# Will this change to a Trainium2 kernel pass its check?

The kernel runs 3 model parts in a row (electra, cnx2, lstm) on the 8 cores of one Trainium2 chip. It is written with Tile and Bass and kept as a source tree under src/, which a build step joins into one file. The check builds it, runs it in the instruction-level simulator with the race detector on, and compares the outputs with a reference. The source before the change passes.

## The change

~~~diff
--- a/src/lstm/config.py
+++ b/src/lstm/config.py
@@ -18,7 +18,7 @@
     "lstm_w_mdown": (None, SPLIT),
     "lstm_b_mdown": (SPLIT,),
 }
-CHUNKS = ((0, 4), (4, 4), (8, 3), (11, 1))
+CHUNKS = ((0, 4), (4, 4), (8, 2), (10, 2))
 BANKS = {"prepare": (5, 6), "gates": (0, 1), "proj": (2, 3), "flip": (4,), "up": (5,), "down": (6,)}
 def slot(kt):
     j, t = divmod(kt, 3)
--- a/src/lstm/tail.py
+++ b/src/lstm/tail.py
@@ -50,11 +50,7 @@
     yield
     for m in range(HT):
         up(env, i, m)
-        if n > 32:
-            env.exchange.gather(t("hall")[:, :, m, :], t("hid")[:, m, :], "R p n -> S p R n")
-            yield
-    if n == 32:
-        env.exchange.gather(t("hall")[:], t("hid")[:], "R p m n -> S p R m n")
+        env.exchange.gather(t("hall")[:, :, m, :], t("hid")[:, m, :], "R p n -> S p R n")
         yield
     ys = env.arena.turn(BANKS["down"], [n, OWN], name="ldown")
     bias_row(env, ys[:], n, env.tile("l_bdown")[:])
--- a/src/schedule.py
+++ b/src/schedule.py
@@ -46,7 +46,7 @@
     y1 = env.dram["y1"] = env.nc.dram_tensor("y1_rows", [384, 768], BF16)
     y2 = env.dram["y2"] = env.nc.dram_tensor("y2_rows", [384, 1536], BF16)
     names = ["l_xin", "l_trail", "l_rows", *(f"l_{t}_{i}" for i in range(len(CHUNKS)) for t in ("all_stats", "hin", "hall"))]
-    env.exchange.open(3 + STEPS + 1 + sum(4 if steps == 1 else 6 for _, steps in CHUNKS), [env.tile(n)[:] for n in names] + [env.dram["y0"][:, :], y1[:, :], y2[:, :]], stream="lstm")
+    env.exchange.open(3 + STEPS + 1 + 6 * len(CHUNKS), [env.tile(n)[:] for n in names] + [env.dram["y0"][:, :], y1[:, :], y2[:, :]], stream="lstm")
 def next_round(env):
     env.exchange.close()
     open_second_round(env)
~~~

## Review

Nothing has been printed yet beyond the change itself, which alters CHUNKS, the gather of hid in src/lstm/tail.py and a round count in src/schedule.py. What does the whole of src/lstm/tail.py do per chunk, and which tiles does it gather?

~~~text
$ cat -n src/lstm/tail.py | sed -n '1,80p'
1	from src.common.env import ACT, ALU
2	from src.common.norms import inverse_root
3	from src.common.pipeline import accumulate
4	from src.common.transposes import flip
5	from src.common.vectors import column
6	from src.lstm.config import BANKS, CHUNKS, EPS, HT, KT, OWN, SEQ, slot
7	from src.lstm.plan import HID
8	def tiles(env, i):
9	    return lambda name: env.tile(f"l_{name}_{i}")
10	def bias_row(env, ps, n, bias):
11	    env.nc.tensor.matmul(ps, lhsT=env.tile("ones")[0:1, :n], rhs=bias, start=True, stop=False)
12	class Projection:
13	    def __init__(self, env):
14	        self.env, self.ps = env, None
15	    def step(self, i):
16	        env, nc = self.env, self.env.nc
17	        first, steps = next(c for c in CHUNKS if c[0] <= i < sum(c))
18	        if i == first:
19	            self.ps = env.arena.turn(BANKS["proj"], [steps * SEQ, OWN], name="proj")
20	        out = self.ps[(i - first) * SEQ : (i - first + 1) * SEQ, :]
21	        bias_row(env, out, SEQ, env.tile("l_bo")[:])
22	        for kt in range(KT):
23	            q, b = slot(kt)
24	            nc.tensor.matmul(out, lhsT=env.tile("l_trail")[:, i + 1, q, b, :], rhs=env.tile("l_wo")[:, kt, :], start=False, stop=kt == KT - 1)
25	def up(env, i, m):
26	    nc, t, n, w, cols = env.nc, tiles(env, i), CHUNKS[i][1] * SEQ, env.tile("l_up"), env.tile("l_hid_cols")
27	    ps = env.arena.turn(BANKS["up"], [128, n], name="lup")
28	    pairs = [(w[:, kt, m * 128 : (m + 1) * 128], t("hin")[:, kt, :]) for kt in range(KT)]
29	    relu = lambda: nc.scalar.activation(t("hid")[:, m, :], ps[:], ACT.Relu, bias=column(env, "l_hid", HID, "lstm_b_mup")[:, m : m + 1])
30	    with env.pipes["side"].section(f"up_{i}_{m}") as s:
31	        full = s.fill(ps, accumulate(ps[:], pairs), [w, t("hin")])
32	        s.run("scalar", relu, [t("hid"), cols], [full], empties=[ps])
33	def tail(env, i, ps):
34	    nc, t, (first, steps) = env.nc, tiles(env, i), CHUNKS[i]
35	    n, rows = steps * SEQ, slice(first * SEQ, (first + steps) * SEQ)
36	    nc.vector.tensor_tensor(t("z")[:], ps[:], t("res")[:], ALU.add)
37	    nc.vector.bn_stats(t("stats")[:], t("z")[:])
38	    env.exchange.gather(t("all_stats")[:], t("stats")[:], "R p c -> S p R c")
39	    yield
40	    small, zn, znT, out = t("small"), t("zn"), t("znT"), t("hin")
41	    nc.vector.bn_aggr(small[:, 0:2], t("all_stats")[:].rearrange("p r c -> p (r c)"))
42	    inverse_root(env, small[:, 2:3], small[:, 1:2], EPS)
43	    nc.vector.tensor_scalar(zn[:], t("z")[:], small[:, 0:1], small[:, 2:3], op0=ALU.subtract, op1=ALU.mult)
44	    nc.vector.tensor_tensor(zn[:], zn[:], env.tile("l_g")[:n, :], ALU.mult)
45	    nc.vector.tensor_tensor(t("znb")[:], zn[:], env.tile("l_b")[:n, :], ALU.add)
46	    flip(env, znT[:, 0:1, :], [t("znb")[:, 0:128]], BANKS["flip"], nc.vector.tensor_copy)
47	    flip(env, znT[0:64, 1:2, :], [t("znb")[:, 128:192]], BANKS["flip"], nc.vector.tensor_copy)
48	    pairs = [(out[:, 0:8, :], znT[:, 0, :]), (out[:, 8:12, :], znT[0:64, 1, :])]
49	    env.exchange.send(pairs, out[:], repeat="R (b u) n -> S (R u) b n", sizes={"u": 16})
50	    yield
51	    for m in range(HT):
52	        up(env, i, m)
53	        if n > 32:
54	            env.exchange.gather(t("hall")[:, :, m, :], t("hid")[:, m, :], "R p n -> S p R n")
55	            yield
56	    if n == 32:
57	        env.exchange.gather(t("hall")[:], t("hid")[:], "R p m n -> S p R m n")
58	        yield
59	    ys = env.arena.turn(BANKS["down"], [n, OWN], name="ldown")
60	    bias_row(env, ys[:], n, env.tile("l_bdown")[:])
61	    for m in range(HT):
62	        for r in range(8):
63	            nc.tensor.matmul(ys[:], lhsT=t("hall")[:, r, m, :], rhs=env.tile("l_down")[:, HT * r + m, :], start=False, stop=(m, r) == (HT - 1, 7))
64	        if m < HT - 1:
65	            yield
66	    nc.vector.tensor_tensor(t("y")[:], ys[:], t("z")[:], ALU.add)
67	    if i == len(CHUNKS) - 1:
68	        env.exchange.gather(env.tile("l_rows")[:], t("y")[:], "R p c -> S p R c")
69	        nc.sync.dma_start(out=env.outs[2][rows, :].rearrange("p (r c) -> p r c", r=8), in_=env.tile("l_rows")[:])
70	        return
71	    every = env.dram["y2"]
72	    env.exchange.gather(every[rows, :].rearrange("p (r c) -> p r c", r=8), t("y")[:], "R p c -> S p R c")
73	    yield
74	    nc.sync.dma_start(out=env.outs[2][rows, :], in_=every[rows, :])
~~~

tail.py showed that each chunk gathers all_stats, sends hin, gathers hall and then y, and that the old single-step chunk gathered hall once for all m. Hazards so far: the round count, the moment at which each generator is advanced, and tile sizes. How does src/schedule.py advance the tails and open the rounds?

~~~text
$ cat -n src/schedule.py | sed -n '1,80p'
1	from src.cnx2 import chain as c_chain
2	from src.cnx2 import load as c_load
3	from src.cnx2 import mlp as c_mlp
4	from src.cnx2.config import PIECES, SHARDS as C_SHARDS
5	from src.cnx2.plan import PLAN as C_PLAN, STAGES as C_STAGES
6	from src.common import consts
7	from src.common.arena import Arena
8	from src.common.env import BF16
9	from src.common.exchange import Exchange
10	from src.common.pipeline import Pipeline
11	from src.common.stream import LIMIT, Stream
12	from src.common.warm import warm
13	from src.common.weave import Side
14	from src.electra import chain as e_chain
15	from src.electra import load as e_load
16	from src.electra import project as e_project
17	from src.electra.config import SHARDS as E_SHARDS
18	from src.electra.plan import PLAN as E_PLAN
19	from src.lstm import chain as l_chain
20	from src.lstm import load as l_load
21	from src.lstm import recur as l_recur
22	from src.lstm.config import CHUNKS, SHARDS as L_SHARDS, STEPS
23	from src.lstm.plan import PLAN as L_PLAN, STAGES as L_STAGES
24	SHARDS = E_SHARDS | C_SHARDS | L_SHARDS
25	ORDER = ["start", "c_load", "e_project", "e_attend_a", "e_rows_a", *C_STAGES, *L_STAGES, "end"]
26	PLAN = consts.PLAN | E_PLAN | C_PLAN | L_PLAN
27	LATE = {"e_attend_b": "c_up_0", "e_rows_b": "c_emit", "e_emit_a": "c_fold_1", "e_emit_b": "l_recur", "c_emit_": "l_recur"}
28	def settle(plan):
29	    early = {"e_attend_b": "e_rows_a", "e_rows_b": "e_rows_a", "e_emit_a": "c_conv_0", "e_emit_b": "c_conv_0", "c_emit": "c_fold_1"}
30	    return {name: (shape, dtype, early.get(first, first), LATE.get(last, last)) for name, (shape, dtype, first, last) in plan.items()}
31	def plan_loads(env):
32	    ll = l_load.loads(env)
33	    small, now = e_load.loads(env)
34	    env.stream.vectors(small + c_load.vector_loads(env))
35	    env.stream.vectors_later = {"e_got_a": ll["small"]}
36	    env.stream.load(now)
37	    rest = c_load.loads(env, 0) + c_load.loads(env, 1) + ll["in"] + ll["back"] + ll["out"] + ll["up"] + ll["down"]
38	    sizes = {"e_got_a": 3.6, "c_edges": 1.2, "c_hall_0_2": 0.6, "c_sizes_0": 0.5, "c_got_0_2": 1.3, "c_hall_1_2": 0.6, "c_sizes_1": 0.5, "c_got_1_2": 0.7}
39	    env.stream.plan({key: (mb * 1e6, LIMIT) for key, mb in sizes.items()} | {"l_xin": (0, 300_000)}, rest)
40	def open_first_round(env):
41	    y0 = env.dram["y0"] = env.nc.dram_tensor("y0_rows", [640, 512], BF16)
42	    names = ["e_got_a", "c_edges", "e_got_b", "c_sizes_0", "c_sizes_1"]
43	    names += [f"c_{t}_{b}_{p}" for t in ("hall", "got") for b in range(2) for p in range(len(PIECES))]
44	    env.exchange.open(3 + 2 * (2 * len(PIECES) + 1) + 1, [env.tile(n)[:] for n in names] + [y0[:, :]])
45	def open_second_round(env):
46	    y1 = env.dram["y1"] = env.nc.dram_tensor("y1_rows", [384, 768], BF16)
47	    y2 = env.dram["y2"] = env.nc.dram_tensor("y2_rows", [384, 1536], BF16)
48	    names = ["l_xin", "l_trail", "l_rows", *(f"l_{t}_{i}" for i in range(len(CHUNKS)) for t in ("all_stats", "hin", "hall"))]
49	    env.exchange.open(3 + STEPS + 1 + sum(4 if steps == 1 else 6 for _, steps in CHUNKS), [env.tile(n)[:] for n in names] + [env.dram["y0"][:, :], y1[:, :], y2[:, :]], stream="lstm")
50	def next_round(env):
51	    env.exchange.close()
52	    open_second_round(env)
53	    l_recur.share_first(env)
54	def run(env, stack):
55	    nc, tc = env.nc, env.tc
56	    env.arena = Arena(tc, stack, settle(PLAN), ORDER)
57	    print("SBUF bytes per partition:", env.arena.used)
58	    env.exchange, env.stream, env.side = Exchange(env), Stream(env), Side()
59	    env.next_round = lambda: next_round(env)
60	    env.pipes = {name: Pipeline(env, name) for name in ("chain", "side")}
61	    with tc.manual_schedule():
62	        e_load.first(env)
63	        consts.make(env)
64	        warm(env, 11)
65	        env.ranks = {"sync": nc.sync.partition_id(), "vector": nc.vector.partition_id(), "gpsimd": nc.gpsimd.partition_id()}
66	        e_project.set_ones(env)
67	        c_load.edges(env)
68	        c_mlp.clear_edges(env)
69	        l_load.clear_pads(env)
70	        open_first_round(env)
71	        plan_loads(env)
72	        e_chain.run(env)
73	        c_chain.run(env)
74	        env.side.add("lstm prepare", l_load.prepare(env))
75	        l_chain.run(env)
76	        env.exchange.close()
~~~

schedule.py showed the count passed to exchange.open: the change replaces 4 or 6 per chunk by 6 per chunk. In what order does src/lstm/chain.py run recurrence steps and tails?

~~~text
$ cat -n src/lstm/chain.py | sed -n '1,60p'
1	from src.cnx2 import emit
2	from src.common.warm import warm
3	from src.electra import emit as e_emit
4	from src.electra.config import SECOND
5	from src.lstm import recur, tail
6	from src.lstm.config import CHUNKS, STEPS
7	def run(env):
8	    side, projection = env.side, tail.Projection(env)
9	    emit.hand_over(env)
10	    side.finish("electra b")
11	    env.stream.advance("l_xin")
12	    side.finish("lstm prepare")
13	    side.add("cnx2 emit", emit.emit(env))
14	    side.add("electra emit b", e_emit.emit(env, SECOND))
15	    side.add("unpack", emit.unpack(env))
16	    warm(env, 6)
17	    side.go("unpack")
18	    names = [f"tail {c}" for c in range(len(CHUNKS))]
19	    ps = recur.drive(env, 0)
20	    for i in range(STEPS):
21	        recur.step(env, i, ps)
22	        side.go("unpack", 1)
23	        if i + 1 < STEPS:
24	            ps = recur.drive(env, i + 1)
25	        if i > 0:
26	            projection.step(i - 1)
27	            for c, (first, steps) in enumerate(CHUNKS):
28	                if first + steps == i:
29	                    side.add(names[c], tail.tail(env, c, projection.ps))
30	        if i in (0, 1, 2, 3):
31	            side.go("cnx2 emit" if i < 2 else "electra emit b")
32	        warm(env, 1 if any(n in side.stages for n in names) else 6)
33	        side.share(names, 2)
34	    warm(env, 6)
35	    projection.step(STEPS - 1)
36	    side.add(names[-1], tail.tail(env, len(CHUNKS) - 1, projection.ps))
37	    side.race()
~~~

tail.py makes its gathers and sends through env.exchange, and schedule.py opens and closes the rounds on it; its code has not been printed. How does src/common/exchange.py use the count given to open, and what do gather, send and close wait on and clear?

~~~text
$ cat -n src/common/exchange.py | sed -n '1,80p'
1	from contextlib import ExitStack
2	from src.common.env import GROUPS
3	class Exchange:
4	    def __init__(self, env):
5	        self.env, self.stack, self.round, self.taken = env, None, None, 0
6	    def open(self, sems, landings, stream=None):
7	        self.stack, self.taken = ExitStack(), 0
8	        self.round = self.stack.enter_context(self.env.tc.collective(replica_groups=GROUPS, shared_outs=landings, sems=sems, stream=stream))
9	    def close(self):
10	        assert self.taken == len(self.round.sems), (self.taken, len(self.round.sems))
11	        self.stack.close()
12	        self.round = None
13	    def send(self, pairs, landing, **pattern):
14	        sem, total = self.round.sems[self.taken], 0
15	        self.taken += 1
16	        for out, in_ in pairs:
17	            total += self.round.remote_dma_broadcast_einops(out, in_, remote_sem=sem, **pattern)
18	        self.round.wait_inc(sem, total, acquire=[landing])
19	    def gather(self, out, in_, pattern, landing=None, **how):
20	        self.send([(out, in_)], out if landing is None else landing, repeat=pattern, **how)
21	    def scatter(self, out, in_, pattern, landing=None, **how):
22	        self.send([(out, in_)], out if landing is None else landing, rearrange=pattern, **how)
~~~

The diff showed CHUNKS and BANKS in src/lstm/config.py but not HT, SEQ or STEPS. What values do HT, KT, SEQ, STEPS and OWN have there?

~~~text
$ cat -n src/lstm/config.py | sed -n '1,40p'
1	D, GATES, SEQ, STEPS, OWN = 1536, 4, 32, 12, 192
2	GROUPS, WIDE, SLIM = 4, 48, 16
3	KT = 12
4	XK = 6
5	HIDDEN, MINE = 3072, 384
6	HT = MINE // 128
7	EPS = 1e-5
8	SPLIT = ("core_a", "core_b", "hbm")
9	SHARDS = {
10	    "lstm_h0": (None, SPLIT),
11	    "lstm_c0": (None, SPLIT),
12	    "lstm_w_o": (None, SPLIT),
13	    "lstm_b_o": (SPLIT,),
14	    "lstm_g_m": (SPLIT,),
15	    "lstm_b_m": (SPLIT,),
16	    "lstm_w_mup": (None, SPLIT),
17	    "lstm_b_mup": (SPLIT,),
18	    "lstm_w_mdown": (None, SPLIT),
19	    "lstm_b_mdown": (SPLIT,),
20	}
21	CHUNKS = ((0, 4), (4, 4), (8, 3), (11, 1))
22	BANKS = {"prepare": (5, 6), "gates": (0, 1), "proj": (2, 3), "flip": (4,), "up": (5,), "down": (6,)}
23	def slot(kt):
24	    j, t = divmod(kt, 3)
25	    return (2 * j + t, 0) if t < 2 else (2 * j, 1)
~~~

chain.py adds a middle tail when first plus steps equals i, so the tail of chunk 2 is now added at i = 10, not 11, and the last tail is still added after the loop; HT is 384 over 128. Open hazards: semaphore pool, PSUM banks, SBUF layout, queue order. tail.py also showed that CHUNKS sizes the projection bank. How does turn in src/common/arena.py hand out PSUM banks?

~~~text
$ cat -n src/common/arena.py | sed -n '1,80p'
1	import concourse.bass as bass
2	from src.common.env import BF16, F32
3	SBUF_BYTES = 207 * 1024
4	BANK_BYTES = 2048
5	BANKS = 8
6	SIZE = {BF16: 2, F32: 4}
7	def width(shape, dtype):
8	    n = SIZE[dtype]
9	    for d in shape[1:]:
10	        n *= d
11	    return -(-n // 32) * 32
12	def lay_out(plan, order):
13	    at = {stage: i for i, stage in enumerate(order)}
14	    placed, offsets = [], {}
15	    for name, (shape, dtype, first, last) in sorted(plan.items(), key=lambda kv: (-width(*kv[1][:2]), kv[0])):
16	        a, b, w = at[first], at[last], width(shape, dtype)
17	        assert a <= b, name
18	        busy = sorted((lo, hi) for lo, hi, c, d in placed if not (d < a or b < c))
19	        spot = 0
20	        for lo, hi in busy:
21	            if spot + w <= lo:
22	                break
23	            spot = max(spot, hi)
24	        offsets[name] = spot
25	        placed.append((spot, spot + w, a, b))
26	        assert spot + w <= SBUF_BYTES, f"{name}: SBUF is full at {spot + w}"
27	    return offsets, max(hi for _, hi, _, _ in placed)
28	class Arena:
29	    def __init__(self, tc, stack, plan, order):
30	        self.plan, self.tiles, self.lasting = plan, {}, {}
31	        self.offsets, self.used = lay_out(plan, order)
32	        self.sbuf = stack.enter_context(tc.tile_pool(name="arena", bufs=1))
33	        self.psum = stack.enter_context(tc.tile_pool(name="banks", bufs=1, space=bass.MemoryType.PSUM))
34	        self.turns = {}
35	    def tile(self, name):
36	        if name not in self.tiles:
37	            shape, dtype, _, _ = self.plan[name]
38	            self.tiles[name] = self.sbuf.tile(list(shape), dtype, name=name, tag=name, offset=self.offsets[name])
39	        return self.tiles[name]
40	    def bank(self, at, shape, dtype=F32, name="bank"):
41	        assert at * BANK_BYTES + width(shape, dtype) <= BANKS * BANK_BYTES
42	        return self.psum.tile(list(shape), dtype, name=f"{name}_{at}", tag=f"{name}_{at}_{self.count()}", offset=at * BANK_BYTES)
43	    def fixed(self, key, at, shape, dtype=F32):
44	        if key not in self.lasting:
45	            self.lasting[key] = self.bank(at, shape, dtype, name=key)
46	        return self.lasting[key]
47	    def count(self):
48	        self.turns["n"] = self.turns.get("n", 0) + 1
49	        return self.turns["n"]
50	    def turn(self, banks, shape, dtype=F32, name="turn"):
51	        k = self.turns[banks] = self.turns.get(banks, -1) + 1
52	        return self.bank(banks[k % len(banks)], shape, dtype, name)
~~~

chain.py calls side.share with the tail names and 2 in each recurrence step and side.race at the end, which decide when each tail's sends and waits are issued. How do share, race, go and add in src/common/weave.py advance the generators?

~~~text
$ cat -n src/common/weave.py | sed -n '1,80p'
1	DONE = object()
2	def run_all(stage):
3	    for _ in stage:
4	        pass
5	class Side:
6	    def __init__(self):
7	        self.stages = {}
8	    def add(self, name, stage):
9	        assert name not in self.stages, name
10	        self.stages[name] = stage
11	    def go(self, name, quanta=1):
12	        for _ in range(quanta):
13	            if name not in self.stages:
14	                return
15	            if next(self.stages[name], DONE) is DONE:
16	                del self.stages[name]
17	    def finish(self, *names):
18	        for name in names:
19	            while name in self.stages:
20	                self.go(name)
21	    def share(self, names, quanta):
22	        for name in names:
23	            while quanta and name in self.stages:
24	                self.go(name)
25	                quanta -= 1
26	    def race(self):
27	        while self.stages:
28	            for name in reversed([*self.stages]):
29	                self.go(name)
~~~

weave.py and tail.py give the hazard: after the change tails 2 and 3 both need six advances to reach line 59, so race may open two ldown tiles on bank 6 before either finishes line 66. arena.py line 42 gives each bank tile its own tag and the offset of its bank, in a pool of one buffer, so two tiles may share bytes. Which documents name the rule for explicit offsets, older tiles on the same bytes, and use after their release?

~~~text
$ grep -rnE 'offset=N|explicit offset|`offset|same bytes|older tile|pool\.tile\(.*offset|bytes of' docs
(library or docs, not printed)
~~~

The grep in docs pointed to 02-tile.md lines 29 to 69, which say that tiles with offsets may overlap and that Tile adds waits on the first write. What do lines 40 to 70 say of a later use of the older tile and of waits that can never end?

~~~text
$ cat -n docs/trainium-docs/programming-models/02-tile.md | sed -n '24,72p'
(library or docs, not printed)
~~~

schedule.py line 61 opens the manual schedule. Which other lines of 02-tile.md name a deadlock, a manual schedule, or the freeing of a slot after the last use?

~~~text
$ grep -rnE '[Dd]eadlock|manual_schedule|last use|frees? |never freed|collective\(|sems=' docs/trainium-docs/programming-models/02-tile.md
(library or docs, not printed)
~~~

02-tile.md line 184 says that in a manual schedule without engines=, as here, each engine keeps the written order while Tile adds the data waits, and line 206 gives the deadlock rule. Do lines 184 to 210 hold any exception for PSUM tiles with offsets or for open matmul groups?

~~~text
$ cat -n docs/trainium-docs/programming-models/02-tile.md | sed -n '180,212p'
(library or docs, not printed)
~~~

Docs lines 184 to 208 gave no exception for PSUM. The total pool of free semaphores was not shown, nor SBUF room, nor the encoding of the 64-column blocks that chunks 2 and 3 now send; these stay open. The two interleaved ldown tiles on bank 6 weigh most. Does the build of the changed kernel stop there?

## Verdict

1. Chunks 2 and 3 become two steps each, and the last tail loses its single hall gather. With HT = 384/128 = 3 it yields once for stats, once for hin and three times for hall, so ldown opens on its sixth advance, not its fourth.
2. Bank 6 is the one entry of BANKS["down"]; ldown lives from tail.py line 59 to line 66, across two yields at line 65.
3. Tail 2 is added at i = 10 but has no advance before race: share gives 2 x 8 = 16 advances for i = 4 to 11, tail 0 takes 9, tail 1 takes 7. Tail 1 closes its ldown in race round 1.
4. Before: tail 3 held bank 6 in rounds 4 to 6 and ran ahead of tail 2 (weave.py line 28), which opened in round 6 after tail 3 ended.
5. Now: tail 3 opens in round 6 and ends in round 8; tail 2 opens in round 6 as well. Its bias_row must wait for the last use of tail 3's ldown (02-tile.md line 48), but the matmuls of rounds 7 and 8 stand behind it on the tensor queue (line 184). Tail 3's last use, the vector add of tail.py line 66, needs those matmuls, so the waits close a cycle.
6. Projection banks: tail 1 reads bank 3 at i = 8, before the turn at i = 11; closed. Count: 3 + 12 + 1 + 24 matches the sends, 6 per tail; closed. SBUF placement, free semaphores and the 64-column encoding remain open, weighed lower.

Forecast: deadlock.

## The check

~~~text
tile_stack_electra_cnx2_lstm.py: 37 modules, 1341 lines
E   concourse.bass_interp.DeadlockException: Deadlock detected!
E   Tile ldown_6_3871 (needed by I-3872, InstMatmult from src/lstm/tail.py:11) is waiting for a slot of tag 'ldown_6_145' of pool 'banks' (bufs=1); live tiles on the bytes of that tag's free slots: ldown_6_3861.
E   If tiles on the same bytes must be live at the same time, give one of them other bytes, for example with offset= or a larger ring window.
Core 0 deadlocked waiting for tile slot ldown_6_3871 (space=PSUM, bytes=262144, tag=Some("ldown_6_145_banks_98")) in I-3872
(cores stuck: [0]; every core's waits and its program are in check.log)
1 failed
~~~

## Finding the cause

The build refused tile ldown_6_3871 behind live ldown_6_3861 on bank 6, confirming the interleaving of tails 2 and 3. Which bank tuples do the lines of src/ name, and does another user already turn (2, 6)?

~~~text
$ grep -rnE 'BANKS = |PROJECT = |JUNK_BANK =|\([0-7], ?[0-7]\)|banks|"flip"' src
src/electra/config.py:16:    banks: dict
src/electra/config.py:23:FIRST = Part("a", 256, 48, 0, "chain", dict(scores=(0, 2), keys=(4, 5, 6), mix=(0, 1), row=4, flip=(2, 3), out=4, sums=(2, 3), up=(0, 1, 2, 3), down=4))
src/electra/config.py:24:SECOND = Part("b", 0, 32, 384, "side", dict(scores=(5,), keys=(5, 6), mix=(5, 6), row=5, flip=(5, 6), out=5, sums=(6, 6), up=(5, 6), down=5))
src/electra/config.py:28:PROJECT = {"flip": (0, 1, 2), "qk": (3, 4), "v": 5, "vectors": (5, 6)}
src/electra/project.py:11:        flip(env, xT[:, :, t * 128 : (t + 1) * 128], [x[:, t, k * 128 : (k + 1) * 128] for k in range(K)], PROJECT["flip"], copy)
src/electra/rows.py:13:    got, norm = t("got")[:].rearrange("p h e -> p (h e)"), ColumnNorm(env, f"e_n1_{part.name}", part.banks["sums"], chan(env, "g_a"), EPS)
src/electra/rows.py:14:    flip(env, t("mixT")[:], [got[:, k * 128 : (k + 1) * 128] for k in range(K)], part.banks["flip"], nc.vector.tensor_copy)
src/electra/rows.py:15:    ps = env.arena.bank(part.banks["out"], [128, K, n], name="out")
src/electra/rows.py:31:    ps = env.arena.turn(part.banks["up"], [128, GROUP, n], name="up")
src/electra/rows.py:45:    ps, last = env.arena.bank(part.banks["down"], [128, K, n], name="down"), (KH - 1, K - 1)
src/electra/rows.py:48:            nc.tensor.matmul(ps[:, c, :], lhsT=down[:, k, c * 128 : (c + 1) * 128], rhs=t("hid")[:, k, :], start=(k, c) == (0, 0), stop=(k, c) == last)
src/electra/rows.py:51:    norm = ColumnNorm(env, f"e_n2_{part.name}", part.banks["sums"], chan(env, "g_m"), EPS)
src/electra/attend.py:7:        ps = env.arena.turn(part.banks["scores"], [128, 2, 512], name="scores")
src/electra/attend.py:14:    row = env.arena.bank(part.banks["row"], [1, part.tiles, 128], name="maxrow")
src/electra/attend.py:22:        ps = env.arena.turn(part.banks["keys"], [128, part.cols], name="keys")
src/electra/attend.py:31:        ps = env.arena.turn(part.banks["mix"], [n, 4, 65], name="mix")
src/electra/load.py:24:    out += [("e_wo", t("e_wo")[:, k : k + 2], wide["w_o"][:, k : k + 2]) for k in (0, 2)]
src/electra/emit.py:11:    flip(env, y[:].rearrange("p (k c) -> p k c", c=128), [yT[:, k, :] for k in range(K)], (5, 6), nc.scalar.copy)
src/cnx2/config.py:15:PIECES = [(0, 1), (2, 3), (4, 5)]
src/cnx2/config.py:16:BANKS = {"prepare": (5, 6), "piece": (0, 1, 2), "sums": (3, 4), "up": (0, 1, 2), "total": 3, "down": (0, 1, 2, 3, 4)}
src/cnx2/mlp.py:30:    for at in (slice(0, 2), slice(2, 3)):
src/cnx2/mlp.py:52:        banks = [env.arena.turn(BANKS["down"], [128, n], name="down") for _ in piece]
src/cnx2/mlp.py:54:            for c, ps in zip(piece, banks):
src/cnx2/emit.py:14:    flip(env, rows[:].rearrange("p (k c) -> p k c", c=128), [y[:, k, :] for k in range(CT)], (5, 6), nc.scalar.copy)
src/common/warm.py:2:JUNK_BANK = 7
src/common/arena.py:5:BANKS = 8
src/common/arena.py:33:        self.psum = stack.enter_context(tc.tile_pool(name="banks", bufs=1, space=bass.MemoryType.PSUM))
src/common/arena.py:50:    def turn(self, banks, shape, dtype=F32, name="turn"):
src/common/arena.py:51:        k = self.turns[banks] = self.turns.get(banks, -1) + 1
src/common/arena.py:52:        return self.bank(banks[k % len(banks)], shape, dtype, name)
src/common/transposes.py:2:def flip(env, out, blocks, banks, copy, rows=None):
src/common/transposes.py:5:    ps = env.arena.turn(banks, [width, len(blocks), n + n % 2], BF16, name="flip")
src/common/vectors.py:17:def turn(env, name, banks):
src/common/vectors.py:20:    flip(env, bf[:], blocks, banks, env.nc.vector.tensor_copy)
src/common/vectors.py:30:def add_through(env, out, w, bias, banks):
src/common/vectors.py:32:    ps = env.arena.turn(banks, [128, tiles], name="bias")
src/common/norms.py:26:    banks: tuple
src/common/norms.py:38:                self.mean = self.env.arena.turn(self.banks, [128, n], name="mean")
src/common/norms.py:47:        v = env.arena.turn(self.banks, [n, 1], name="var")
src/common/norms.py:55:        self.rstd = env.arena.turn(self.banks, [128, n], name="rstd")
(44 lines in all)
~~~

chain.py lines 30 and 31 advance electra emit b at i = 2 and 3, before the first tail is added at i = 4. Which PSUM banks and yields does src/electra/emit.py use, and can a bank stay held across a yield?

~~~text
$ cat -n src/electra/emit.py | sed -n '1,30p'
1	from src.cnx2.config import HALO
2	from src.common.transposes import flip
3	from src.electra.config import K
4	def hand_over(env, part):
5	    nc, edge, yT = env.nc, env.tile("e_edge"), env.tile(f"e_yT_{part.name}")
6	    nc.vector.tensor_copy(edge[:, 0], yT[:, :, part.each - HALO :])
7	    nc.vector.tensor_copy(edge[:, 1], yT[:, :, :HALO])
8	    env.exchange.gather(env.tile("c_edges")[:, 1:9], edge[:].rearrange("p e k c -> p (e k c)"), "R p c -> S p R c")
9	def emit(env, part):
10	    nc, y, yT, every = env.nc, env.tile(f"e_y_{part.name}"), env.tile(f"e_yT_{part.name}"), env.dram["y0"]
11	    flip(env, y[:].rearrange("p (k c) -> p k c", c=128), [yT[:, k, :] for k in range(K)], (5, 6), nc.scalar.copy)
12	    rows = slice(part.row, part.row + part.cols)
13	    env.exchange.gather(every[rows, :], y[:], "R p c -> S (R p) c")
14	    yield
15	    nc.sync.dma_start(out=env.outs[0][rows, :], in_=every[rows, :])
16	    yield
~~~

The refusal named I-3872 from tail.py line 11 as the waiting matmul. Which lines of check.log list the waits and show the live tile ldown_6_3861 together with the matmuls queued behind I-3872?

~~~text
$ grep -rnE 'ldown_6_38|I-3872|SBUF bytes' check.log
3:Core 0, ins I-3873, InstMatmult from src/lstm/tail.py:59 deadlocked waiting for instruction I-3872, InstMatmult from src/lstm/tail.py:11 to start in instruction I-3873
80:Core 0, ins I-3924, BassTilePoolBoundary (release boundary of pool banks) from src/main.py:7 deadlocked waiting for instruction I-3872, InstMatmult from src/lstm/tail.py:11 to complete in instruction I-3924
124:Core 0, ins I-3925, BassTilePoolBoundary (release boundary of pool arena) from src/main.py:7 deadlocked waiting for instruction I-3872, InstMatmult from src/lstm/tail.py:11 to complete in instruction I-3925
148:Core 0, ins I-4330, BassTileRelease from test_sim_stack_electra_cnx2_lstm.py::865 deadlocked waiting for instruction I-3872, InstMatmult from src/lstm/tail.py:11 to complete in instruction I-4330
149:Core 0, ins I-4365, BassTileRelease from test_sim_stack_electra_cnx2_lstm.py::865 deadlocked waiting for instruction I-3872, InstMatmult from src/lstm/tail.py:11 to complete in instruction I-4365
240:Core 0 deadlocked waiting for tile slot ldown_6_3871 (space=PSUM, bytes=262144, tag=Some("ldown_6_145_banks_98")) in instruction I-3872
1078:E   Tile ldown_6_3871 (needed by I-3872, InstMatmult from src/lstm/tail.py:11) is waiting for a slot of tag 'ldown_6_145' of pool 'banks' (bufs=1); live tiles on the bytes of that tag's free slots: ldown_6_3861.
~~~

check.log line 1078 names I-3872, the bias matmul of tail.py line 11, as waiting behind live ldown_6_3861. emit.py flips into banks 5 and 6 and no printed tuple is (2, 6). Does a second bank for down let both tails accumulate, and do the outputs match?

The message names ldown_6_3871, whose bias matmul at tail.py line 11 waits on bank 6 behind ldown_6_3861. The changed CHUNKS line makes chunk 3 two steps long, and the tail.py hunk gathers hall once per m for it, so tails 2 and 3 both reach line 59 on their sixth advance. Side.race (weave.py lines 26 to 29) runs tail 3 first: it opens ldown on bank 6 and yields at line 65 with two thirds of its matmuls left. Tail 2 then takes the same bank, since BANKS["down"] holds 6 alone. Tail 3's last use of it, the vector add at line 66, needs matmuls that stand later on the tensor queue. Before the change tail 3 opened in round 4 and closed in round 6, ahead of tail 2.

~~~diff
--- a/src/lstm/config.py
+++ b/src/lstm/config.py
@@ -19,7 +19,7 @@
     "lstm_b_mdown": (SPLIT,),
 }
 CHUNKS = ((0, 4), (4, 4), (8, 2), (10, 2))
-BANKS = {"prepare": (5, 6), "gates": (0, 1), "proj": (2, 3), "flip": (4,), "up": (5,), "down": (6,)}
+BANKS = {"prepare": (5, 6), "gates": (0, 1), "proj": (2, 3), "flip": (4,), "up": (5,), "down": (2, 6)}
 def slot(kt):
     j, t = divmod(kt, 3)
     return (2 * j + t, 0) if t < 2 else (2 * j, 1)
~~~

The check likely passes. Tail 0 takes bank 2 at i = 6, between projections 0 and 2; tail 1 takes bank 6 at i = 11. In race round 6 tail 3 takes bank 2 and tail 2 takes bank 6, after projection 2 is read in round 1 and tail 1 has ended.

~~~text
tile_stack_electra_cnx2_lstm.py: 37 modules, 1341 lines
E   concourse.bass_interp.DeadlockException: Deadlock detected!
E   Tile ldown_2_3035 (needed by I-3036, InstMatmult from src/lstm/tail.py:11) is waiting for a slot of tag 'ldown_2_121' of pool 'banks' (bufs=1); live tiles on the bytes of that tag's free slots: proj_2_2854.
E   If tiles on the same bytes must be live at the same time, give one of them other bytes, for example with offset= or a larger ring window.
Core 0 deadlocked waiting for tile slot ldown_2_3035 (space=PSUM, bytes=262144, tag=Some("ldown_2_121_banks_98")) in I-3036
(cores stuck: [0]; every core's waits and its program are in check.log)
1 failed
~~~

The result did not show success: ldown_2_3035 waits behind proj_2_2854. FIRST in electra/config.py also turns the tuple (2, 3), so Arena.turn likely started the projections on bank 3. Which proj, flip and ldown tiles on which banks does check.log show?

~~~text
$ grep -rnE 'out=\[sym_ap\((proj|ldown|flip)_[0-9]+_[0-9]+\)|slot_key.*tile_name|ldown_2_3035|proj_[0-9]_[0-9]+' check.log
5369:Core 0 deadlocked waiting for tile slot ldown_2_3035 (space=PSUM, bytes=262144, tag=Some("ldown_2_121_banks_98")) in instruction I-3036
6207:E   Tile ldown_2_3035 (needed by I-3036, InstMatmult from src/lstm/tail.py:11) is waiting for a slot of tag 'ldown_2_121' of pool 'banks' (bufs=1); live tiles on the bytes of that tag's free slots: proj_2_2854.
~~~

A bank used for flips may be a steadier second bank for ldown than one of the projection pair, whose parity follows other users. Does flip in src/common/transposes.py fill and empty its bank without a yield, so that bank 4 is free between advances?

~~~text
$ grep -rnE . src/common/transposes.py
1:from src.common.env import BF16
2:def flip(env, out, blocks, banks, copy, rows=None):
3:    nc = env.nc
4:    n, width = blocks[0].shape
5:    ps = env.arena.turn(banks, [width, len(blocks), n + n % 2], BF16, name="flip")
6:    for k, block in enumerate(blocks):
7:        nc.tensor.transpose(ps[:, k, :n], block, env.tile("ident")[:n, :n])
8:    copy(out, ps[:, :, :n])
~~~

The earlier list of banks was cut at 40 of 44 lines, so users of bank 4 in src/lstm were not all shown. Which lines of src/lstm name BANKS, arena or banks?

~~~text
$ grep -rnE 'BANKS|arena\.|banks|add_through|flip\(' src/lstm
src/lstm/recur.py:2:from src.lstm.config import BANKS, GATES, GROUPS, KT, SEQ, WIDE, XK, slot
src/lstm/recur.py:13:    ps = env.arena.turn(BANKS["gates"], [128, GATES, WIDE], name="gates")
src/lstm/config.py:22:BANKS = {"prepare": (5, 6), "gates": (0, 1), "proj": (2, 3), "flip": (4,), "up": (5,), "down": (2, 6)}
src/lstm/tail.py:6:from src.lstm.config import BANKS, CHUNKS, EPS, HT, KT, OWN, SEQ, slot
src/lstm/tail.py:19:            self.ps = env.arena.turn(BANKS["proj"], [steps * SEQ, OWN], name="proj")
src/lstm/tail.py:27:    ps = env.arena.turn(BANKS["up"], [128, n], name="lup")
src/lstm/tail.py:46:    flip(env, znT[:, 0:1, :], [t("znb")[:, 0:128]], BANKS["flip"], nc.vector.tensor_copy)
src/lstm/tail.py:47:    flip(env, znT[0:64, 1:2, :], [t("znb")[:, 128:192]], BANKS["flip"], nc.vector.tensor_copy)
src/lstm/tail.py:55:    ys = env.arena.turn(BANKS["down"], [n, OWN], name="ldown")
src/lstm/load.py:4:from src.lstm.config import BANKS, D, GATES, GROUPS, KT, OWN, SEQ, WIDE, XK
src/lstm/load.py:35:    vectors.turn(env, "l_hid", BANKS["prepare"])
~~~

check.log showed the blocked bias matmul of tail 0 but no list of bank owners. transposes.py lines 5 to 8 turn, fill and copy out a flip bank without a yield, and in src/lstm only tail.py lines 46 and 47 turn the flip bank. Does bank 4 as the second bank for down clear both cycles and pass?

The message names ldown_2_3035, likely of tail 0, the first to turn (2, 6), held up by live proj_2_2854. Arena.turn (arena.py line 51) counts by tuple, and FIRST in electra/config.py also lists (2, 3) for flip and sums, so the projections of lstm likely start on bank 3: projection 1, opened at i = 5 and read at i = 8, then lies on bank 2, where tail 0 opens ldown at i = 6. The matmuls of projection 1 for steps 6 and 7 stand later on the tensor queue; those for steps 4 and 5 stand ahead. That came from the earlier choice of bank 2. The first cause stays: CHUNKS and the per-m hall gather make tails 2 and 3 open ldown in the same race round. Bank 4 holds flips, each copied out within one advance.

~~~diff
--- a/src/lstm/config.py
+++ b/src/lstm/config.py
@@ -19,7 +19,7 @@
     "lstm_b_mdown": (SPLIT,),
 }
 CHUNKS = ((0, 4), (4, 4), (8, 2), (10, 2))
-BANKS = {"prepare": (5, 6), "gates": (0, 1), "proj": (2, 3), "flip": (4,), "up": (5,), "down": (2, 6)}
+BANKS = {"prepare": (5, 6), "gates": (0, 1), "proj": (2, 3), "flip": (4,), "up": (5,), "down": (4, 6)}
 def slot(kt):
     j, t = divmod(kt, 3)
     return (2 * j + t, 0) if t < 2 else (2 * j, 1)
~~~

The check likely passes. Tail 0 holds bank 4 from i = 6 to i = 7, and tail 1 flips there at i = 9 and takes bank 6 at i = 11. Tails 2 and 3 flip in race round 2 and take one bank each in round 6, so no ldown meets a live tile.

~~~text
tile_stack_electra_cnx2_lstm.py: 37 modules, 1341 lines
Relative error of output 0 in the simulator: 2.749e-03
Relative error of output 1 in the simulator: 4.246e-03
Relative error of output 2 in the simulator: 5.147e-03
1 passed
~~~

## Why

With two steps in the last chunk and hall gathered once per m, tails 2 and 3 both open ldown on their sixth advance. Side.race advances tail 3 first; it yields with matmuls unwritten, and tail 2 then opens ldown on bank 6 too, ahead of those matmuls on the tensor queue. The build named ldown_6_3871 behind live ldown_6_3861; the passing version differs from that one only in BANKS["down"], now (4, 6).

The first try slipped on the verdict's item 6, which put projection 1 on bank 3: proj_2_2854 was live on bank 2 when tail 0 opened ldown there. FIRST's turns of (2, 3) likely shifted the parity; no run isolates that.

In these runs, an ldown opened on a bank whose earlier tile still had matmuls to be written deadlocked; ldowns opened after the earlier tile's uses were written held.

Read before the verdict: src/lstm/tail.py:1-80, src/schedule.py:1-80, src/lstm/chain.py:1-60, src/common/exchange.py:1-80, src/lstm/config.py:1-40, src/common/arena.py:1-80, src/common/weave.py:1-80, docs/trainium-docs/programming-models/02-tile.md:24-72, docs/trainium-docs/programming-models/02-tile.md:180-212.
